# Will this change to a Trainium2 kernel pass its check?

The kernel runs 3 model parts in a row (gptneo, yuan, nllbd) on the 8 cores of one Trainium2 chip. It is written with Tile and Bass and kept as a source tree under src/, which a build step joins into one file. The check builds it, runs it in the instruction-level simulator with the race detector on, and compares the outputs with a reference. The source before the change passes.

## The change

~~~diff
--- a/src/common/arena.py
+++ b/src/common/arena.py
@@ -105,7 +105,7 @@
     "y_pn": (1, (128,), F32),
     **{f"y_sc{i}": (2 + i, (4, 4, 32), F32) for i in range(2)},
     **{f"y_mx{i}": ((0, 6)[i], (128,), F32) for i in range(2)},
-    **{f"y_y1{c}": (2 + c, (128,), F32) for c in range(2)},
+    **{f"y_y1{c}": ((2, 5)[c], (128,), F32) for c in range(2)},
     "n_u0": (0, (256,), F32),
     "n_u1": (4, (256,), F32),
     "n_mx": (0, (128,), F32),
--- a/src/nllbd/plan.py
+++ b/src/nllbd/plan.py
@@ -4,7 +4,7 @@
 SEMS += ["n_ht", "n_hida", "n_hidv", "n_dn", "n_dna", "n_dnv", "n_y2", "n_y2e"]
 SITES = ("a", "c", "m")
 SLOTS = [f"n_pay_{s}" for s in SITES] + ["n_mix_a", "n_mix_c", "n_parts", "n_y2_all"]
-MEM, W_CK, W_CV, W_QKV, W_CQ = 25, 26, 27, 32, 35
+MEM, W_CK, W_CV, W_QKV, W_CQ = 24, 25, 26, 31, 35
 W_O, W_UP, W_CO, W_DOWN = 36, 37, 38, 39
 WIDTH = {"a": 384, "c": 128, "m": 512}
 COL = {"a": 0, "c": 384, "m": 512}
--- a/src/schedule.py
+++ b/src/schedule.py
@@ -55,7 +55,6 @@
     warm.run(core, 3, "warm", core.mem["y_v1"][:, 0, :])
     output.run(core, 0)
     norms.send(core, 0, core.mem["y1_own"][:, 0:128], core.mem["y1_own"][:, 0:128])
-    output.run(core, 1)
 def decode(core):
     mem = core.mem
     w = mem["n_w_qkv"].rearrange("p r n -> p (r n)")[:, 0:512]
@@ -66,7 +65,7 @@
     attend.run(core, 0)
     prepare.row(core, 1, 0)
     prepare.row(core, 1, 1)
-    warm.run(core, 3, "warm", w)
+    output.run(core, 1)
     residual.add(core, 0)
     norms.send(core, 1, mem["n_x"], mem["n_x_bf"])
     residual.keep(core, 0)
--- a/src/yuan/output.py
+++ b/src/yuan/output.py
@@ -12,10 +12,10 @@
 def run(core, c):
     pe, dve, mem, sem = core.nc.tensor, core.nc.vector, core.mem, core.sem
     acc, mix, w = mem[f"y_y1{c}"], mem["y_mix"], mem["y_w_o"][:, :, c, :]
-    i = W_O + c
+    i = W_O[c]
     pe.wait_ge(sem[RING_NAMES[i % RING]], 16 * (i // RING + 1))
     pe.wait_ge(sem["y_soft"], 16)
-    pe.wait_ge(sem["n_meme"], 5)
+    pe.wait_ge(sem["n_ptv"], c)
     pe.wait_ge(sem["y_res"], 1)
     pe.matmul(acc, mem["ident"], mem["y0_res"][:, c, :], start=True, stop=False)
     pe.wait_ge(sem["y_mixes"], ARRIVED)
--- a/src/yuan/plan.py
+++ b/src/yuan/plan.py
@@ -2,7 +2,8 @@
 SEMS = ["y_kt", "y_kta", "y_ktv", "y_norm", "y_tp", "y_hTa", "y_hTv", "y_proj", "y_rot", "y_qkv", "y_q", "y_qe", "y_sn", "y_sc"]
 SEMS += ["y_qx", "y_soft", "y_exp", "y_dg", "y_pv", "y_pn", "y_mx", "y_mix", "y_out", "y_y1", "y_res"]
 SLOTS = ["y_mixes", "y_y1_all"]
-K0, W_QKV, K1, V0, W_O, SOURCES, V1 = 8, 12, 15, 19, 23, 25, 28
+K0, W_QKV, K1, V0, SOURCES, V1 = 8, 12, 15, 19, 24, 27
+W_O = (23, 34)
 BANKS = 32
 def cache(core, which, chunk):
     src = core.ins[f"yuan_{which}_past"][:, :, :, :].rearrange("(n l) h (s j) e -> (l h s) n (j e)", l=2, j=4)
@@ -19,5 +20,5 @@
     for c in range(2):
         cols = ins["yuan_w_o"][:, bass.ds(pid * 128 + 1024 * c, 128)].rearrange("(k p) n -> p k n", p=128)
         w_o.append((mem["y_w_o"][:, :, c, :], cols, [("y_proj", 2)]))
-    return k[:4] + w + k[4:] + v[:4] + w_o + sources + v[4:] + projections
+    return k[:4] + w + k[4:] + v[:4] + w_o[:1] + sources + v[4:] + projections[:3] + w_o[1:] + projections[3:]
 
~~~

## Review

The change moves PSUM tile y_y11 to bank 5, delays output.run for c=1, moves one weight load in a ring, and swaps a wait. How does src/schedule.py order the stages around the moved call?

~~~text
$ cat -n src/schedule.py | sed -n '1,80p'
1	from src.common import consts, exchange, stream, vectors, warm
2	from src.gptneo import down, norm, reduce, up
3	from src.gptneo import plan as gptneo
4	from src.nllbd import attend, ffn, prepare, residual, sources
5	from src.nllbd import norm as norms
6	from src.nllbd import plan as nllbd
7	from src.yuan import keys, output, project, rotary, scores, softmax, values
8	from src.yuan import plan as yuan
9	SEMS = consts.NAMES + stream.RING_NAMES + vectors.NAMES + gptneo.SEMS + yuan.SEMS + nllbd.SEMS
10	SLOTS = exchange.SLOTS + gptneo.SLOTS + yuan.SLOTS + nllbd.SLOTS
11	def run(core):
12	    gptneo.load_input(core)
13	    vectors.load(core)
14	    sync = core.nc.sync
15	    stream.issue(core, sync, gptneo.stream(core), gptneo.UP)
16	    stream.issue(core, sync, yuan.stream(core, sync.partition_id(), nllbd.sources(core), nllbd.projections(core)), yuan.K0)
17	    consts.build(core)
18	    pid = core.nc.gpsimd.partition_id()
19	    norm.run(core)
20	    gptneo.own_input(core, pid)
21	    vectors.own_gains(core, pid)
22	    consts.build_late(core)
23	    up.run(core)
24	    vectors.spread_turns(core)
25	    down.run(core)
26	    reduce.send_parts(core)
27	    keys.transpose(core, range(0, 8))
28	    reduce.run(core)
29	    output.residual(core, pid)
30	    keys.transpose(core, range(8, 16))
31	    project.run(core)
32	    rotary.turn(core)
33	    rotary.flip(core)
34	    rotary.expand(core, 0)
35	    scores.new(core)
36	    for n in range(16, 32):
37	        scores.cached(core, 0, [2 * n - 32, 2 * n - 31])
38	        keys.transpose(core, [n])
39	    rotary.expand(core, 1)
40	    softmax.run(core, 0)
41	    scores.cached(core, 1, range(16))
42	    softmax.new_value(core, 0)
43	    sources.flip(core)
44	    scores.cached(core, 1, range(16, 32))
45	    sources.keys(core)
46	    sources.values(core)
47	    values.run(core, 0, range(4))
48	    softmax.run(core, 1)
49	    values.close(core, 0)
50	    softmax.new_value(core, 1)
51	    values.run(core, 1, range(4))
52	    values.close(core, 1)
53	    values.send(core)
54	    prepare.row(core, 0, 0)
55	    warm.run(core, 3, "warm", core.mem["y_v1"][:, 0, :])
56	    output.run(core, 0)
57	    norms.send(core, 0, core.mem["y1_own"][:, 0:128], core.mem["y1_own"][:, 0:128])
58	    output.run(core, 1)
59	def decode(core):
60	    mem = core.mem
61	    w = mem["n_w_qkv"].rearrange("p r n -> p (r n)")[:, 0:512]
62	    stream.issue(core, core.nc.scalar, nllbd.late(core, "a"), nllbd.W_O)
63	    prepare.row(core, 0, 1)
64	    norms.project(core, 0)
65	    attend.queries(core, 0)
66	    attend.run(core, 0)
67	    prepare.row(core, 1, 0)
68	    prepare.row(core, 1, 1)
69	    warm.run(core, 3, "warm", w)
70	    residual.add(core, 0)
71	    norms.send(core, 1, mem["n_x"], mem["n_x_bf"])
72	    residual.keep(core, 0)
73	    stream.issue(core, core.nc.scalar, nllbd.late(core, "c"), nllbd.W_CO)
74	    prepare.row(core, 2, 0)
75	    warm.run(core, 1, "warm", w)
76	    norms.project(core, 1)
77	    attend.queries(core, 1)
78	    attend.run(core, 1)
79	    prepare.row(core, 2, 1)
80	    warm.run(core, 1, "warm", w)
~~~

src/schedule.py shows the call for c=1 moving from line 58 to line 69, behind norms.project, attend.queries, attend.run and three prepare.row calls, ahead of residual.add. What does output.run wait on, and which engines does it use?

~~~text
$ cat -n src/yuan/output.py | sed -n '1,60p'
1	import concourse.bass as bass
2	from src.common.exchange import ARRIVED, gather
3	from src.common.stream import RING, RING_NAMES
4	from src.yuan.plan import W_O
5	def residual(core, pid):
6	    pool, mem, sem = core.nc.gpsimd, core.mem, core.sem
7	    pool.wait_ge(sem["g_y0_all"], ARRIVED)
8	    y0 = mem["y0"].rearrange("p r f -> p (r f)")
9	    for c in range(2):
10	        i = pool.tensor_copy(mem["y0_res"][:, c, :], y0[:, bass.ds(pid * 128 + 1024 * c, 128)])
11	    i.then_inc(sem["y_res"], 1)
12	def run(core, c):
13	    pe, dve, mem, sem = core.nc.tensor, core.nc.vector, core.mem, core.sem
14	    acc, mix, w = mem[f"y_y1{c}"], mem["y_mix"], mem["y_w_o"][:, :, c, :]
15	    i = W_O + c
16	    pe.wait_ge(sem[RING_NAMES[i % RING]], 16 * (i // RING + 1))
17	    pe.wait_ge(sem["y_soft"], 16)
18	    pe.wait_ge(sem["n_meme"], 5)
19	    pe.wait_ge(sem["y_res"], 1)
20	    pe.matmul(acc, mem["ident"], mem["y0_res"][:, c, :], start=True, stop=False)
21	    pe.wait_ge(sem["y_mixes"], ARRIVED)
22	    for k in range(16):
23	        i = pe.matmul(acc, mix[:, k // 2, k % 2, :], w[:, k, :], start=False, stop=k == 15)
24	    i.then_inc(sem["y_out"], 1)
25	    dve.wait_ge(sem["y_out"], c + 1)
26	    dve.tensor_copy(mem["y1_own"][:, 128 * c : 128 * c + 128], acc).then_inc(sem["y_y1"], 1)
27	def spread(core):
28	    core.nc.gpsimd.wait_ge(core.sem["y_y1"], 2)
29	    gather(core, core.mem["y1"], core.mem["y1_own"], "y_y1_all", "sent", "R p f -> S p R f")
~~~

The schedule lines do not show the contents of the ring. What order of loads, guards and numbers does src/yuan/plan.py give around w_o and the projections?

~~~text
$ cat -n src/yuan/plan.py | sed -n '1,30p'
1	import concourse.bass as bass
2	SEMS = ["y_kt", "y_kta", "y_ktv", "y_norm", "y_tp", "y_hTa", "y_hTv", "y_proj", "y_rot", "y_qkv", "y_q", "y_qe", "y_sn", "y_sc"]
3	SEMS += ["y_qx", "y_soft", "y_exp", "y_dg", "y_pv", "y_pn", "y_mx", "y_mix", "y_out", "y_y1", "y_res"]
4	SLOTS = ["y_mixes", "y_y1_all"]
5	K0, W_QKV, K1, V0, W_O, SOURCES, V1 = 8, 12, 15, 19, 23, 25, 28
6	BANKS = 32
7	def cache(core, which, chunk):
8	    src = core.ins[f"yuan_{which}_past"][:, :, :, :].rearrange("(n l) h (s j) e -> (l h s) n (j e)", l=2, j=4)
9	    dst = core.mem[f"y_{which}{chunk // 4}"]
10	    return dst[:, 8 * (chunk % 4) : 8 * (chunk % 4) + 8, :], src[:, 8 * chunk : 8 * chunk + 8, :]
11	def stream(core, pid, sources, projections):
12	    mem, ins = core.mem, core.ins
13	    w = [(mem["y_w_qkv"][:, :, i, :], ins[f"yuan_w_{n}"][:, :].rearrange("(k p) n -> p k n", p=128), []) for i, n in enumerate("qkv")]
14	    k = [(*cache(core, "k", c), []) for c in range(8)]
15	    k[4][2].append(("g_up", 2))
16	    v = [(*cache(core, "v", c), []) for c in range(8)]
17	    v[0][2].append(("g_dn", 4))
18	    w_o = []
19	    for c in range(2):
20	        cols = ins["yuan_w_o"][:, bass.ds(pid * 128 + 1024 * c, 128)].rearrange("(k p) n -> p k n", p=128)
21	        w_o.append((mem["y_w_o"][:, :, c, :], cols, [("y_proj", 2)]))
22	    return k[:4] + w + k[4:] + v[:4] + w_o + sources + v[4:] + projections
~~~

The plan numbers of nllbd also change. What loads do sources and projections return, in which order and with which guards?

~~~text
$ cat -n src/nllbd/plan.py | sed -n '1,70p'
1	from src.common.exchange import ARRIVED
2	SEMS = ["n_rows", "n_rowe", "n_mem", "n_meme", "n_pay", "n_payt", "n_paye", "n_payc", "n_stat", "n_u", "n_post"]
3	SEMS += ["n_flip", "n_flipe", "n_sc", "n_max", "n_exp", "n_prob", "n_pt", "n_pte", "n_ptv", "n_mix", "n_mixe", "n_x", "n_xc", "n_xs"]
4	SEMS += ["n_ht", "n_hida", "n_hidv", "n_dn", "n_dna", "n_dnv", "n_y2", "n_y2e"]
5	SITES = ("a", "c", "m")
6	SLOTS = [f"n_pay_{s}" for s in SITES] + ["n_mix_a", "n_mix_c", "n_parts", "n_y2_all"]
7	MEM, W_CK, W_CV, W_QKV, W_CQ = 25, 26, 27, 32, 35
8	W_O, W_UP, W_CO, W_DOWN = 36, 37, 38, 39
9	WIDTH = {"a": 384, "c": 128, "m": 512}
10	COL = {"a": 0, "c": 384, "m": 512}
11	BIAS = {"a": "nllbd_b_q", "c": "nllbd_b_cq", "m": "nllbd_b_up"}
12	def rows(core, n):
13	    return core.ins["nllbd_w_" + n][:, :].rearrange("(r p) n -> p r n", p=128)
14	def sources(core):
15	    w = [(core.mem["n_w_" + n], core.ins["nllbd_w_" + n][:, :].rearrange("(p r) n -> p r n", p=128), [("y_proj", 2)]) for n in ("ck", "cv")]
16	    return [(core.mem["n_mem"], core.ins["nllbd_mem"][:, :].rearrange("(c p) d -> p c d", p=128), [("y_qkv", 2)]), *w]
17	def projections(core):
18	    w = core.mem["n_w_qkv"]
19	    loads = [(w[:, :, 128 * i : 128 * i + 128], rows(core, n), []) for i, n in enumerate("qkv")]
20	    return loads + [(core.mem["n_w_cq"], rows(core, "cq"), [("y_mixes", ARRIVED)])]
21	def late(core, site):
22	    return [(core.mem["n_w_" + n], rows(core, n), [(f"n_pay_{site}", ARRIVED)]) for n in {"a": ("o", "up"), "c": ("co", "down")}[site]]
~~~

The files give the new order: w_o0 23, sources 24 to 26, v4 to v7 27 to 30, qkv 31 to 33, w_o1 34, cq 35, matching the edited constants. The bank of y_y11 changes from 3 to 5. Which tiles in src/common/arena.py share PSUM bank 5 with the new y_y11?

~~~text
$ cat -n src/common/arena.py | sed -n '81,160p'
81	    "vrow": (R8 + 38 * KB + 512, (128,), BF),
82	    "mask": (R8 + 38 * KB + 768, (128,), BF),
83	    "ident": (R8 + 39 * KB, (128,), BF),
84	    "ones": (R8 + 39 * KB + 256, (128,), BF),
85	    "cs": (R8 + 39 * KB + 512, (2, 64), BF),
86	    "vec": (R8 + 40 * KB, (96,), F32),
87	    "vec_bf": (R8 + 40 * KB + 384, (96,), BF),
88	    "small": (R8 + 40 * KB + 576, (40,), F32),
89	    "half": (R8 + 40 * KB + 736, (1,), F32),
90	    "gown": (R8 + 40 * KB + 768, (3,), F32),
91	}
92	SBUF = REGIONS | GPTNEO | YUAN | NLLBD | KEPT
93	PSUM = {
94	    "vec_p": (7, (96,), BF),
95	    "cs_p": (7, (128,), F32),
96	    **{f"t{i}": (i, (4, 128), BF) for i in range(4)},
97	    **{f"g_dn{i}": (i, (2, 256), F32) for i in range(4)},
98	    **{f"g_up{i}": (4 + i, (4, 128), F32) for i in range(2)},
99	    "g_y0": (6, (256,), F32),
100	    **{f"y_kt{i}": ((4, 5, 7)[i], (2, 512), BF) for i in range(3)},
101	    "y_qk": (6, (4, 2, 64), F32),
102	    "y_v": (0, (256,), F32),
103	    "y_tp": (1, (6, 128), BF),
104	    "y_sn": (1, (2, 128), F32),
105	    "y_pn": (1, (128,), F32),
106	    **{f"y_sc{i}": (2 + i, (4, 4, 32), F32) for i in range(2)},
107	    **{f"y_mx{i}": ((0, 6)[i], (128,), F32) for i in range(2)},
108	    **{f"y_y1{c}": (2 + c, (128,), F32) for c in range(2)},
109	    "n_u0": (0, (256,), F32),
110	    "n_u1": (4, (256,), F32),
111	    "n_mx": (0, (128,), F32),
112	    "n_payp": (1, (128,), BF),
113	    "n_qp": (1, (128,), BF),
114	    "n_kp": (5, (128,), BF),
115	    **{f"n_htp{c}": ((1, 5)[c], (2, 128), BF) for c in range(2)},
116	    **{f"n_sc{h}": (2 + h, (384,), F32) for h in range(2)},
117	    **{f"n_dn{h}": (2 + h, (512,), F32) for h in range(2)},
118	    **{f"n_pt{h}": (4 + h, (3, 128), BF) for h in range(2)},
119	    "n_rowp": (6, (512,), F32),
120	    **{f"n_memp{c}": ((4, 5, 7)[c], (8, 128), BF) for c in range(3)},
121	    "n_memk": (5, (384,), F32),
122	    "n_memv": (7, (3, 128), F32),
123	    "n_y": (7, (128,), F32),
124	    "warm": (5, (512,), F32),
125	}
~~~

In src/common/arena.py bank 5 also holds g_up1, n_kp, n_pt1, n_htp1, n_memp1, n_memk, y_kt1 and warm. Hazards: (a) bank 5 reuse before and after c=1, (b) the lost n_meme wait, (c) late w_o1 load. The new place of output.run lies inside the nllbd stages. What does attend.run in src/nllbd/attend.py wait on, and where does it raise n_ptv?

~~~text
$ cat -n src/nllbd/attend.py | sed -n '1,80p'
1	from src.common.types import ACT, ALU, FREE
2	from src.common.exchange import gather
3	BLOCKS = (1, 3)
4	FLIPPED = (2, 1)
5	def queries(core, i):
6	    nc, mem, sem = core.nc, core.mem, core.sem
7	    pe, act, dve = nc.tensor, nc.scalar, nc.vector
8	    if i == 0:
9	        pe.wait_ge(sem["mask"], 2)
10	        for h in range(2):
11	            pe.matmul(mem[f"n_sc{h}"][:, :128], mem["ident"], mem["mask"], start=True, stop=False)
12	    pe.wait_ge(sem["n_post"], (2, 6)[i])
13	    for b, bank in ((0, "n_qp"), (1, "n_kp"))[: FLIPPED[i]]:
14	        pe.transpose(mem[bank], mem["n_out"][:, 128 * b : 128 * b + 128], mem["ident"]).then_inc(sem["n_flip"], 1)
15	    act.wait_ge(sem["n_flip"], 2 * i + 1)
16	    act.activation(mem["n_qT"], mem["n_qp"], ACT.Copy, scale=0.125).then_inc(sem["n_flipe"], 1)
17	    if i == 0:
18	        dve.wait_ge(sem["n_flip"], 2)
19	        dve.tensor_copy(mem["n_kT"], mem["n_kp"]).then_inc(sem["n_flipe"], 1)
20	def run(core, i):
21	    nc, mem, sem = core.nc, core.mem, core.sem
22	    pe, act, dve, pool = nc.tensor, nc.scalar, nc.vector, nc.gpsimd
23	    n, kT, small = 128 * BLOCKS[i], mem[("n_kT", "n_ckT")[i]], mem["small"]
24	    value = (lambda c: mem["n_out"][:, 256:384]) if i == 0 else (lambda c: mem["n_cv"][:, c, :])
25	    pe.wait_ge(sem["n_flipe"], (2, 3)[i])
26	    if i == 1:
27	        pe.wait_ge(sem["n_meme"], 5)
28	    for h in range(2):
29	        hs = slice(64 * h, 64 * h + 64)
30	        pe.matmul(mem[f"n_sc{h}"][:, :n], mem["n_qT"][hs, :], kT[hs, :], start=i == 1, stop=True).then_inc(sem["n_sc"], 1)
31	    for h in range(2):
32	        dve.wait_ge(sem["n_sc"], 2 * i + h + 1)
33	        dve.reduce_max(small[:, 32 + h : 33 + h], mem[f"n_sc{h}"][:, :n], FREE, negate=True).then_inc(sem["n_max"], 1)
34	    for h in range(2):
35	        act.wait_ge(sem["n_max"], 2 * i + h + 1)
36	        act.activation(mem["n_p"][:, h, :n], mem[f"n_sc{h}"][:, :n], ACT.Exp, bias=small[:, 32 + h : 33 + h], accum_out=small[:, 34 + h : 35 + h]).then_inc(sem["n_exp"], 1)
37	    for h in range(2):
38	        dve.wait_ge(sem["n_exp"], 2 * i + h + 1)
39	        dve.reciprocal(small[:, 36 + h : 37 + h], small[:, 34 + h : 35 + h]).then_inc(sem["n_prob"], 1)
40	        dve.wait_ge(sem["n_prob"], 4 * i + 2 * h + 1)
41	        dve.tensor_scalar(mem["n_pb"][:, h, :n], mem["n_p"][:, h, :n], small[:, 36 + h : 37 + h], None, ALU.mult).then_inc(sem["n_prob"], 1)
42	        pe.wait_ge(sem["n_prob"], 4 * i + 2 * h + 2)
43	        for c in range(BLOCKS[i]):
44	            x = pe.transpose(mem[f"n_pt{h}"][:, c, :], mem["n_pb"][:, h, 128 * c : 128 * c + 128], mem["ident"])
45	        x.then_inc(sem["n_pt"], 1)
46	    act.wait_ge(sem["n_pt"], 2 * i + 1)
47	    act.copy(mem["n_pT"][:, 0, : BLOCKS[i], :], mem["n_pt0"][:, : BLOCKS[i], :]).then_inc(sem["n_pte"], 1)
48	    dve.wait_ge(sem["n_pt"], 2 * i + 2)
49	    dve.tensor_copy(mem["n_pT"][:, 1, : BLOCKS[i], :], mem["n_pt1"][:, : BLOCKS[i], :]).then_inc(sem["n_ptv"], 1)
50	    pe.wait_ge(sem["n_post"], (4, 6)[i])
51	    for h in range(2):
52	        hs = slice(64 * h, 64 * h + 64)
53	        pe.wait_ge(sem[("n_pte", "n_ptv")[h]], i + 1)
54	        for c in range(BLOCKS[i]):
55	            x = pe.matmul(mem["n_mx"][hs, :], value(c)[:, hs], mem["n_pT"][:, h, c, :], start=c == 0, stop=c == BLOCKS[i] - 1)
56	    x.then_inc(sem["n_mix"], 1)
57	    act.wait_ge(sem["n_mix"], i + 1)
58	    if i == 1:
59	        act.wait_ge(sem["sent"], 96)
60	    act.copy(mem["n_mix_own"], mem["n_mx"]).then_inc(sem["n_mixe"], 1)
61	    pool.wait_ge(sem["n_mixe"], i + 1)
62	    gather(core, mem["n_mixes"], mem["n_mix_own"], ("n_mix_a", "n_mix_c")[i], "sent", "R p f -> S p R f")
~~~

The rows for site 1 are prepared ahead of the moved call. Which engines, waits and PSUM tiles does src/nllbd/prepare.py use?

~~~text
$ cat -n src/nllbd/prepare.py | sed -n '1,60p'
1	from src.common.stream import RING, RING_NAMES
2	from src.common.vectors import ROWS, WIDTHS, first
3	from src.nllbd.plan import BIAS, COL, SITES, W_CQ, W_QKV, W_UP, WIDTH
4	VECTORS = [(f"nllbd_g_{s}", f"nllbd_b_{s}") for s in SITES]
5	def row(core, i, j):
6	    pe, act, mem, sem = core.nc.tensor, core.nc.scalar, core.mem, core.sem
7	    site = SITES[i]
8	    w, ps, cols = mem[("n_w_qkv", "n_w_cq", "n_w_up")[i]], mem["n_rowp"][:, : WIDTH[site]], slice(COL[site], COL[site] + WIDTH[site])
9	    for load in (range(W_QKV, W_QKV + 3), [W_CQ], [W_UP])[i]:
10	        pe.wait_ge(sem[RING_NAMES[load % RING]], 16 * (load // RING + 1))
11	    pe.wait_ge(sem["y_mix"], 2)
12	    pe.wait_ge(sem["n_rowe"], 2 * i + j)
13	    pe.wait_ge(sem["n_meme"], 5)
14	    at = first(ROWS, VECTORS[i][j])
15	    for r in range(8):
16	        vec = mem["vec_bf"][:, at + r : at + r + 1].to_broadcast([128, 128])
17	        x = pe.matmul(ps, vec, w[:, r, :], start=r == 0, stop=r == 7 and j == 0)
18	    if j == 1:
19	        b = first(WIDTHS, BIAS[site])
20	        x = pe.matmul(ps, mem["ones"][0:1, :], mem["brow"][0:1, b : b + WIDTH[site]], start=False, stop=True)
21	    x.then_inc(sem["n_rows"], 1)
22	    act.wait_ge(sem["n_rows"], 2 * i + j + 1)
23	    act.copy(mem["n_rows"][:, j, cols], ps).then_inc(sem["n_rowe"], 1)
~~~

The moved call stands ahead of residual.add. What does src/nllbd/residual.py wait on and read?

~~~text
$ cat -n src/nllbd/residual.py | sed -n '1,60p'
1	from src.common.exchange import ARRIVED
2	from src.common.stream import RING, RING_NAMES
3	from src.common.types import ALU
4	from src.common.vectors import WIDTHS, first
5	from src.nllbd.plan import W_CO, W_O
6	def add(core, i):
7	    nc, mem, sem = core.nc, core.mem, core.sem
8	    pe, act, dve = nc.tensor, nc.scalar, nc.vector
9	    acc, at = mem["n_y"], first(WIDTHS, ("nllbd_b_o", "nllbd_b_co")[i])
10	    pe.wait_ge(sem["n_xc"], 2 * i)
11	    pe.matmul(acc, mem["ones"][0:1, :], mem["brow"][0:1, at : at + 128], start=True, stop=False)
12	    if i == 0:
13	        pe.matmul(acc, mem["ident"], mem["y1_own"][:, 0:128], start=False, stop=False)
14	    else:
15	        pe.wait_ge(sem["n_x"], 1)
16	        pe.matmul(acc, mem["ident"], mem["n_x_bf"], start=False, stop=False)
17	        pe.matmul(acc, mem["ident"], mem["n_x_lo"], start=False, stop=False)
18	    load = (W_O, W_CO)[i]
19	    pe.wait_ge(sem[RING_NAMES[load % RING]], 16 * (load // RING + 1))
20	    pe.wait_ge(sem[("n_mix_a", "n_mix_c")[i]], ARRIVED)
21	    for r in range(8):
22	        x = pe.matmul(acc, mem["n_mixes"][:, r, :], mem[("n_w_o", "n_w_co")[i]][:, r, :], start=False, stop=r == 7)
23	    x.then_inc(sem["n_xs"], 1)
24	    act.wait_ge(sem["n_xs"], i + 1)
25	    act.copy(mem["n_x_bf"], acc).then_inc(sem["n_xc"], 1)
26	    dve.wait_ge(sem["n_xc"], 2 * i + 1)
27	    dve.tensor_copy(mem["n_x"], acc).then_inc(sem["n_xc"], 1)
28	def keep(core, i):
29	    dve, mem, sem = core.nc.vector, core.mem, core.sem
30	    dve.wait_ge(sem["n_xc"], 2 * i + 2)
31	    dve.tensor_tensor(mem["n_x_lo"], mem["n_x"], mem["n_x_bf"], ALU.subtract).then_inc(sem["n_x"], 1)
~~~

PE's waits in residual.add and prepare.row include n_xc and n_rowe. What do norms.send and norms.project wait on in src/nllbd/norm.py, on which engines?

~~~text
$ cat -n src/nllbd/norm.py | sed -n '1,80p'
1	from src.common.exchange import ARRIVED, gather
2	from src.common.types import ACT, ALU, F32
3	from src.nllbd.plan import COL, SITES, WIDTH
4	BEFORE = (3, 5, 7)
5	def send(core, i, x, x_bf):
6	    nc, mem, sem = core.nc, core.mem, core.sem
7	    pe, act, dve, pool = nc.tensor, nc.scalar, nc.vector, nc.gpsimd
8	    pay = mem["n_pay"]
9	    for eng in (pe, dve):
10	        eng.wait_ge(*((sem["y_y1"], 1) if i == 0 else (sem["n_xc"], 2 * i - (eng is pe))))
11	    for eng in (act, dve):
12	        eng.wait_ge(sem["sent"], 16 * BEFORE[i])
13	    pe.transpose(mem["n_payp"], x_bf, mem["ident"]).then_inc(sem["n_payt"], 1)
14	    act.wait_ge(sem["gown"], 1)
15	    act.wait_ge(sem["n_payt"], i + 1)
16	    act.activation(pay[:, 0:128], mem["n_payp"], ACT.Copy, scale=mem["gown"][:, i : i + 1]).then_inc(sem["n_paye"], 1)
17	    dve.bn_stats(pay.bitcast(F32)[:, 64:70], x).then_inc(sem["n_pay"], 1)
18	    pool.wait_ge(sem["n_paye"], i + 1)
19	    pool.wait_ge(sem["n_pay"], i + 1)
20	    gather(core, mem["n_got"].bitcast(F32), pay.bitcast(F32), f"n_pay_{SITES[i]}", "sent", "R p f -> S p R f")
21	PIECES = (((0, 256), (256, 384)), ((0, 128),), ((0, 256), (256, 512)))
22	POSTS = (0, 4, 6, 10)
23	US = (0, 2, 3)
24	def project(core, i):
25	    nc, mem, sem = core.nc, core.mem, core.sem
26	    pe, dve, pool = nc.tensor, nc.vector, nc.gpsimd
27	    site = SITES[i]
28	    got, small, u, z = mem["n_got"], mem["small"], (mem["n_u0"], mem["n_u1"]), mem["n_z"]
29	    w, rows = mem[("n_w_qkv", "n_w_cq", "n_w_up")[i]], mem["n_rows"][:, :, COL[site] : COL[site] + WIDTH[site]]
30	    dve.wait_ge(sem[f"n_pay_{site}"], ARRIVED)
31	    dve.bn_aggr(small[:, 16:18], got.bitcast(F32)[:, :, 64:70]).then_inc(sem["n_stat"], 1)
32	    dve.wait_ge(sem["n_stat"], 3 * i + 1)
33	    dve.tensor_scalar(small[:, 18:19], small[:, 17:18], 1e-5, None, ALU.add).then_inc(sem["n_stat"], 1)
34	    pool.wait_ge(sem["n_stat"], 3 * i + 2)
35	    pool.tensor_tensor(small[:, 19:20], small[:, 18:19], mem["half"], ALU.pow).then_inc(sem["n_stat"], 1)
36	    pe.wait_ge(sem[f"n_pay_{site}"], ARRIVED)
37	    dve.wait_ge(sem["n_rowe"], 2 * i + 2)
38	    for j, (a, b) in enumerate(PIECES[i]):
39	        at = POSTS[i] + 2 * j
40	        for r in range(8):
41	            x = pe.matmul(u[j][:, : b - a], got[:, r, 0:128], w[:, r, a:b], start=r == 0, stop=r == 7)
42	        x.then_inc(sem["n_u"], 1)
43	        dve.wait_ge(sem["n_u"], US[i] + j + 1)
44	        dve.scalar_tensor_tensor(z[:, a:b], rows[:, 0, a:b], small[:, 16:17], u[j][:, : b - a], ALU.mult, ALU.subtract, reverse1=True).then_inc(sem["n_post"], 1)
45	        dve.wait_ge(sem["n_post"], at + 1)
46	        dve.wait_ge(sem["n_stat"], 3 * i + 3)
47	        dve.scalar_tensor_tensor(mem["n_out"][:, a:b], z[:, a:b], small[:, 19:20], rows[:, 1, a:b], ALU.mult, ALU.add).then_inc(sem["n_post"], 1)
~~~

PE waits on n_xc 1 in norms.send, which src/nllbd/residual.py line 25 raises from ACT. What does warm.run write, and with which waits?

~~~text
$ cat -n src/common/warm.py | sed -n '1,20p'
1	def run(core, n, bank, data):
2	    pe, mem = core.nc.tensor, core.mem
3	    for _ in range(n):
4	        pe.matmul(mem[bank], mem["ident"], data, start=True, stop=True)
~~~

src/common/warm.py shows bare PE matmuls over the whole of warm without waits; line 75 of src/schedule.py is the next one after c=1, and the DVE copy of y_y11 is not named by any PE wait on y_y1 2. The question of automatic ordering depends on how the kernel opens its context. Which mode of Tile does src/main.py use?

~~~text
$ cat -n src/main.py | sed -n '1,50p'
1	from concourse.mybir import EngineType
2	from src import schedule
3	from src.common import exchange
4	from src.common.core import Core
5	ALL = ("core_a", "core_b", "hbm")
6	def input_shard_spec():
7	    cols, rows, vec = (None, ALL), (ALL, None), (ALL,)
8	    spec = {"gptneo_w_up": cols, "gptneo_b_up": vec, "gptneo_b_down": vec, "gptneo_w_down": rows}
9	    spec |= {f"yuan_w_{n}": cols for n in "qkv"}
10	    spec |= {f"yuan_{n}_past": (None, ALL, None, None) for n in "kv"}
11	    for n in ("q", "k", "v", "o", "cq", "ck", "cv", "co", "up", "down"):
12	        spec[f"nllbd_w_{n}"] = rows if n == "down" else cols
13	        spec[f"nllbd_b_{n}"] = vec
14	    return spec
15	def tile_stack_gptneo_yuan_nllbd_kernel(tc, ins, outs):
16	    nc = tc.nc
17	    core = Core(tc, ins, schedule.SEMS)
18	    mem = core.mem
19	    with exchange.opened(core, schedule.SLOTS) as cc:
20	        core.open(cc, schedule.SLOTS)
21	        with tc.tile_critical(name="layers"):
22	            schedule.run(core)
23	        with tc.tile_critical(name="decode", sync_engine=EngineType.Pool):
24	            schedule.decode(core)
25	        tc.no_sync_barrier()
26	        cc.wait_inc(core.slot["y_y1_all"], exchange.ARRIVED, acquire=[mem["y1"]])
27	    nc.sync.dma_start(outs[0][:, :], mem["y0"].rearrange("p r f -> p (r f)"))
28	    for c in range(2):
29	        half = outs[1][:, 1024 * c : 1024 * c + 1024].rearrange("p (r f) -> p r f", r=8)
30	        nc.sync.dma_start(half, mem["y1"][:, :, 128 * c : 128 * c + 128])
31	    nc.scalar.dma_start(outs[2][:, :], mem["y2"].rearrange("p r f -> p (r f)"))
~~~

src/main.py lines 21 to 24 put schedule.run and schedule.decode into two tile_critical blocks, and the moved call crosses from the first to the second. The release of y_w_qkv through y_proj 2 guards the bytes of w_o1, and W_QKV in yuan is unchanged. Which engine raises y_proj in src/yuan/project.py, and behind which reads?

~~~text
$ cat -n src/yuan/project.py | sed -n '1,45p'
1	from src.common import flip
2	from src.common.exchange import ARRIVED
3	from src.common.stream import RING, RING_NAMES
4	from src.common.types import ACT, ALU
5	from src.common.vectors import ROWS, first
6	from src.yuan.plan import W_QKV
7	def run(core):
8	    nc, mem, sem = core.nc, core.mem, core.sem
9	    pe, act, dve, pool = nc.tensor, nc.scalar, nc.vector, nc.gpsimd
10	    y0, y0T, small, w = mem["y0"].rearrange("p r n -> p (r n)"), mem["y_y0T"], mem["small"], mem["y_w_qkv"]
11	    act.wait_ge(sem["g_y0_all"], ARRIVED)
12	    act.activation(mem["y_sq"], y0, ACT.Square, accum_out=small[:, 0:1]).then_inc(sem["y_norm"], 1)
13	    dve.wait_ge(sem["y_norm"], 1)
14	    dve.tensor_scalar(small[:, 1:2], small[:, 0:1], 1.0 / 2048, 1e-6, ALU.mult, ALU.add).then_inc(sem["y_norm"], 1)
15	    pool.wait_ge(sem["y_norm"], 2)
16	    pool.tensor_tensor(small[:, 2:3], small[:, 1:2], mem["half"], ALU.pow).then_inc(sem["y_norm"], 1)
17	    pe.wait_ge(sem["g_y0_all"], ARRIVED)
18	    flip.blocks(core, y0, y0T, mem["vec"][:, first(ROWS, "yuan_g_a") :][:, 0:16], None, "y_tp", "y_hTa", "y_hTv")
19	    for i in (W_QKV, W_QKV + 1):
20	        pe.wait_ge(sem[RING_NAMES[i % RING]], 16 * (i // RING + 1))
21	    pe.wait_ge(sem["g_y0"], 1)
22	    pe.wait_ge(sem["y_hTa"], 2)
23	    pe.wait_ge(sem["y_hTv"], 2)
24	    qk, v = mem["y_qk"].rearrange("p a b c -> p (a b c)"), mem["y_v"]
25	    for k in range(16):
26	        i = pe.matmul(qk, y0T[:, k, :], w[:, k, 0:2, :].rearrange("p a n -> p (a n)"), start=k == 0, stop=k == 15)
27	    i.then_inc(sem["y_proj"], 1)
28	    i = W_QKV + 2
29	    pe.wait_ge(sem[RING_NAMES[i % RING]], 16 * (i // RING + 1))
30	    for k in range(16):
31	        i = pe.matmul(v, y0T[:, k, :], w[:, k, 2, :], start=k == 0, stop=k == 15)
32	    i.then_inc(sem["y_proj"], 1)
~~~

src/yuan/project.py raises y_proj 2 behind the last read of y_w_qkv. The open point for the run: does the detector report PE's write of warm at line 75 of src/schedule.py beside the DVE copy of y_y11?

## Verdict

1. The change moves output.run(core, 1) from block "layers" into "decode" (src/main.py 21 to 24), y_y11 from bank 3 to bank 5, and the w_o1 load to place 34.
2. Loads: the order is w_o0 23, sources 24 to 26, v4 to v7 27 to 30, qkv 31 to 33, w_o1 34, cq 35. The edited constants match. w_o1 keeps y_proj 2, which project.py line 32 raises behind the last read of y_w_qkv. Its earlier neighbours wait for nothing from c=1, so no cycle appears.
3. Before c=1: PE waits n_ptv 1, the DVE read of n_pt1 (attend.py 49); n_kp is covered by n_flipe 2. The dropped n_meme 5 is still waited for in prepare.row line 13. Entry into bank 5 is ordered.
4. After c=1: DVE reads y_y11 (output.py 26) and raises y_y1 to 2. The wait for 2 is Pool's in spread (output.py 28).
5. Now PE goes on to residual.add (n_xc 0, ring, n_mix_a), norms.send (n_xc 1, raised by ACT, residual.py 25), prepare.row(2, 0) (ring, y_mix 2, n_rowe 4 from ACT, n_meme 5), then warm at line 75, which writes 512 columns of bank 5. None of these waits follows the DVE copy; its follower n_xc 2 is waited for by DVE.
6. PE's write and DVE's read of bank 5 are unordered: likely a PSUM bank conflict, a data race.

Forecast: data race.

## The check

~~~text
tile_stack_gptneo_yuan_nllbd.py: 33 modules, 1069 lines
E   concourse.bass_interp.WorkerRaceCondition: Worker process crashed during simulation: 1 (exit code 1), 2 (exit code 1), 3 (exit code 1), 4 (exit code 1), 5 (exit code 1), 6 (exit code 1), 7 (exit code 1), 8 (exit code 1)
E   Worker 1 raised bass_rust.PsumBankConflict: PSUM bank conflict (core 0): PE WRITE(bank5) and the earlier DVE READ(bank5) both use PSUM bank 5, partitions 0-31, and nothing orders them: the earlier instruction is DVE instruction #122 and engine PE is only synchronized with DVE instructions through #121. Two engines may not access one 2048-byte PSUM bank within the same 32-partition quadrant at the same time, reads included and whether or not their bytes overlap (here partitions 0-127 on DVE and 0-127 on PE): the bank is one single-ported RAM per partition and the hardware does not arbitrate. On trn2 the NEFF runs to completion and NRT reports TRAINIUM_NC_ERROR_TYPE_PSUM_COLLISION (NRT_EXEC_COMPLETED_WITH_ERR, code 1004), a colliding read can return corrupted data and a colliding Activation or DVE write is mostly dropped; measured for every pairing of a PE write, an Activation read or write and a DVE read or write in one block, clean across quadrants and across banks. Order the two with a semaphore wait, or put them on different banks. (neuron-cc's scheduler fences such pairs, in a
E   Prior Instruction I-1786 : DVE TensorCopy wait:S[y_out]>=2 out=[dt.bfloat16@timed_kernel/y1_own_1604_set+128:[[256, 128], [1, 128]]] in=[dt.float32@bank5_set:[[512, 128], [1, 128]]]  update:S[y_y1]++1 layer=timed_kernel
E   Current Instruction I-1843 :  PE Matmult out=[dt.float32@bank5_set:[[512, 128], [1, 512]]] in=[dt.bfloat16@timed_kernel/n_w_qkv_149_set:[[3072, 128], [1, 512]], dt.bfloat16@timed_kernel/ident_221_set:[[128, 128], [1, 128]]] start_tensor_calc=True stop_tensor_calc=True tile_size=(128, 128) tile_position=(0, 0)  layer=timed_kernel
E   Prior READ AP: PhysicalAccessPattern(ap=[[512, 128], [1, 128]], offset=0, dtype=dt.float32, dynamic_ap_info=None, memref='bank5', memsetref='bank5_set', shape_register=None, bass_ap=None)
E   Current WRITE AP: PhysicalAccessPattern(ap=[[512, 128], [1, 512]], offset=0, dtype=dt.float32, dynamic_ap_info=None, memref='bank5', memsetref='bank5_set', shape_register=None, bass_ap=None)
E   Prior Instruction Traceback:
E     File "test_sim_stack_gptneo_yuan_nllbd.py", line 1161, in test_tile_stack_gptneo_yuan_nllbd
E       _rtest()
E     File "test_sim_stack_gptneo_yuan_nllbd.py", line 867, in test_tile_stack_gptneo_yuan_nllbd
E       _ret = tile_stack_gptneo_yuan_nllbd_kernel(tc, ins, outs)
E     File "src/main.py:24, in tile_stack_gptneo_yuan_nllbd_kernel
E       schedule__decode(core)
E     File "src/schedule.py:68, in schedule__decode
E       yuan_output__run(core, 1)
E     File "src/yuan/output.py:26, in yuan_output__run
E       dve.tensor_copy(mem["y1_own"][:, 128 * c : 128 * c + 128], acc).then_inc(sem["y_y1"], 1)
E   Current Instruction Traceback:
E     File "test_sim_stack_gptneo_yuan_nllbd.py", line 1161, in test_tile_stack_gptneo_yuan_nllbd
E       _rtest()
E     File "test_sim_stack_gptneo_yuan_nllbd.py", line 867, in test_tile_stack_gptneo_yuan_nllbd
E       _ret = tile_stack_gptneo_yuan_nllbd_kernel(tc, ins, outs)
E     File "src/main.py:24, in tile_stack_gptneo_yuan_nllbd_kernel
E       schedule__decode(core)
E     File "src/schedule.py:74, in schedule__decode
E       common_warm__run(core, 1, "warm", w)
E     File "src/common/warm.py:4, in common_warm__run
E       pe.matmul(mem[bank], mem["ident"], data, start=True, stop=True)
E   (The other workers' errors are in this exception's `raised`, and on stderr.)
1 failed
~~~

## Finding the cause

The run answered yes: the detector reports PE's warm matmul, now line 74 of src/schedule.py, against the DVE copy at line 26 of src/yuan/output.py, both in bank 5. Does one PE wait on y_y1 2 ahead of that warm.run cure it?

The message names a PsumBankConflict in bank 5: DVE's copy of y_y11 at src/yuan/output.py line 26 reads the bank, and PE's matmul from warm.run at src/schedule.py line 74 writes it. The detector places PE behind DVE instructions through #121, while the copy is #122. Between the two, PE waits on n_xc 1, raised by ACT's copy, and on n_rowe 4, raised by ACT; the ring, n_mix_a, y_mix and n_meme waits do not follow the copy either. The copy raises y_y1 to 2, which Pool awaits in output.spread. The old call stood in the block "layers", and y_y11 lay in bank 3. The change moved the call to line 68, ahead of this warm, and put y_y11 into bank 5, where warm lies.

~~~diff
--- a/src/schedule.py
+++ b/src/schedule.py
@@ -71,6 +71,7 @@
     residual.keep(core, 0)
     stream.issue(core, core.nc.scalar, nllbd.late(core, "c"), nllbd.W_CO)
     prepare.row(core, 2, 0)
+    core.nc.tensor.wait_ge(core.sem["y_y1"], 2)
     warm.run(core, 1, "warm", w)
     norms.project(core, 1)
     attend.queries(core, 1)
~~~

The check likely passes. PE waits for y_y1 2 before warm writes bank 5, so the DVE read is ordered. The wait cannot block: the copy needs y_out 2, which PE raises earlier in its own order. The move of the work and of the load stays.

~~~text
tile_stack_gptneo_yuan_nllbd.py: 33 modules, 1070 lines
Relative error of output 0 in the simulator: 2.730e-03
Relative error of output 1 in the simulator: 3.998e-03
Relative error of output 2 in the simulator: 6.332e-03
1 passed
~~~

## Why

The change moves output.run(core, 1) into the "decode" block and places y_y11 in PSUM bank 5, where warm also lies. DVE copies y_y11 into y1_own at src/yuan/output.py line 26 and raises y_y1 to 2; PE then wrote warm from src/schedule.py line 74 with no wait that follows this copy. The check reported PsumBankConflict between these two instructions. Adding only a PE wait for y_y1 at 2 ahead of that warm.run made the check pass. The runs do not test the bank move and the call move separately. To carry away: with y_y11 and warm both in bank 5, PE's warm matmul failed when nothing ordered it behind DVE's copy and held behind a wait for y_y1 at 2, while the source before the change passed with y_y11 in bank 3.

Read before the verdict: src/schedule.py:1-80, src/yuan/output.py:1-60, src/yuan/plan.py:1-30, src/nllbd/plan.py:1-70, src/common/arena.py:81-160, src/nllbd/attend.py:1-80, src/nllbd/prepare.py:1-60, src/nllbd/residual.py:1-60, src/nllbd/norm.py:1-80, src/common/warm.py:1-20, src/main.py:1-50, src/yuan/project.py:1-45.
